# Will this change to a Trainium2 kernel pass its check?

The kernel runs 3 model parts in a row (tinyllama, hgrn, minicpm2) on the 8 cores of one Trainium2 chip. It is written with Tile and Bass and kept as a source tree under src/, which a build step joins into one file. The check builds it, runs it in the instruction-level simulator with the race detector on, and compares the outputs with a reference. The source before the change passes.

## The change

~~~diff
--- a/src/common/boxes.py
+++ b/src/common/boxes.py
@@ -1,23 +1,21 @@
 from src.common.arena import Buf
-from src.common.chunks import COUNT, HALF, HALVES, WIDTH
+from src.common.chunks import COUNT, HALF, WIDTH
 from src.common.types import BF16, CORES, F32, P
 HID_TILES = 8
 PLAN = [
     *[Buf(f"box{c}{i}", (P, CORES * 2 * WIDTH), BF16, "start", "end") for c in range(COUNT) for i in range(2)],
     *[Buf(f"row_box{c}{i}", (CORES, WIDTH), F32, "start", "end") for c in range(COUNT) for i in range(2)],
-    *[Buf(f"y_box{i}", (HALF, CORES, 2 * P), BF16, "start", "end") for i in range(HALVES)],
     Buf("hid_box", (P, CORES * HID_TILES * WIDTH), BF16, "start", "end"),
 ]
 class Boxes:
     def __init__(self, arena):
         self.wide = [[arena.take(f"box{c}{i}") for i in range(2)] for c in range(COUNT)]
         self.rows = [[arena.take(f"row_box{c}{i}") for i in range(2)] for c in range(COUNT)]
-        self.y = [arena.take(f"y_box{i}") for i in range(HALVES)]
         self.hid = arena.take("hid_box")
         self.turn, self.row_turn = [0] * COUNT, [0] * COUNT
     def all(self):
         pairs = [box for kind in (self.wide, self.rows) for pair in kind for box in pair]
-        return [box[:] for box in (*pairs, *self.y, self.hid)]
+        return [box[:] for box in (*pairs, self.hid)]
     def next(self, c, width=WIDTH, parts=2):
         box = self.wide[c][self.turn[c] % 2]
         self.turn[c] += 1
@@ -26,6 +24,12 @@
         box = self.rows[c][self.row_turn[c] % 2]
         self.row_turn[c] += 1
         return box[:]
+    def outputs(self):
+        n = CORES * 2 * P
+        flat = [self.hid[0:HALF, i * n : (i + 1) * n] for i in range(CORES * HID_TILES * WIDTH // n)]
+        spare, busy = self.wide[0][(self.turn[0] + 1) % 2], self.wide[1][(self.turn[1] + 1) % 2]
+        flat += [spare[0:HALF, 0:n], busy[0:HALF, n // 2 : n + n // 2]]
+        return [x.rearrange("p (r f) -> p r f", r=CORES) for x in flat]
     def hidden(self, first, tiles):
         lo, n = first * CORES * WIDTH, tiles * CORES * WIDTH
         return self.hid[:, lo : lo + n].rearrange("p (r i t) -> p r i t", r=CORES, i=tiles)
--- a/src/common/outputs.py
+++ b/src/common/outputs.py
@@ -1,16 +1,22 @@
+from src.common.arena import each
 from src.common.chunks import HALF, HALVES, WIDTH
 from src.common.types import BF16, P
-def send(kit, c, y, tok, out):
-    nc = kit.nc
-    ps = kit.bank("tr", [HALF, HALVES, 2, P], dtype=BF16)
-    for i in range(HALVES):
-        for j in range(2):
-            nc.tensor.transpose(ps[:, i, j, :], y[:, j, i * HALF : (i + 1) * HALF], kit.consts.ident[:])
-    nc.scalar.copy(tok[:], ps[:].rearrange("p i j f -> p i (j f)"))
-    owners = out.shape[-1] // (2 * P)
-    for i, got in enumerate(kit.boxes.y):
-        kit.line.gather(got[:], tok[:, i, :], "R p f -> S p R f")
+PLAN = [b for layer in range(2) for b in each(f"y_tok{layer}_", (HALF, HALVES, 2 * P), BF16, "h_close", "m_close")]
+class Outputs:
+    def __init__(self, kit):
+        self.kit, self.places = kit, kit.boxes.outputs()
+    def turn(self, layer, c, y):
+        nc = self.kit.nc
+        tok = self.kit.take(f"y_tok{layer}_{c}")
+        ps = self.kit.bank("tr", [HALF, HALVES, 2, P], dtype=BF16)
+        for i in range(HALVES):
+            for j in range(2):
+                nc.tensor.transpose(ps[:, i, j, :], y[:, j, i * HALF : (i + 1) * HALF], self.kit.consts.ident[:])
+        nc.scalar.copy(tok[:], ps[:].rearrange("p i j f -> p i (j f)"))
+        return tok
+    def store(self, c, i, tok, out):
+        got, owners = self.places.pop(0), out.shape[-1] // (2 * P)
+        self.kit.line.gather(got, tok[:, i, :], "R p f -> S p R f")
         lo = c * WIDTH + i * HALF
-        store = nc.sync.dma_start(out=out[lo : lo + HALF, :].rearrange("p (r f) -> p r f", r=owners), in_=got[:, 0:owners, :])
-    return store
+        self.kit.nc.sync.dma_start(out=out[lo : lo + HALF, :].rearrange("p (r f) -> p r f", r=owners), in_=got[:, 0:owners, :])
 
--- a/src/hgrn/close.py
+++ /dev/null
@@ -1,4 +0,0 @@
-from src.common import outputs
-def store(kit, c):
-    return outputs.send(kit, c, kit.kept["h_y"][c], kit.take(f"h_y_tok{c}"), kit.outs[1])
-
--- a/src/hgrn/enter.py
+++ b/src/hgrn/enter.py
@@ -1,17 +1,21 @@
 from src.common import norms
 from src.common.exchange import ROWS
 from src.common.types import ACT
-def run(kit, c):
+def prepare(kit, c):
     nc = kit.nc
     y = kit.kept["t_y"][c]
-    gy, sq, ss = (kit.take(f"h_{name}{c}") for name in ("gy", "sq0", "ss0"))
+    gy, sq = kit.take(f"h_gy{c}"), kit.take(f"h_sq0{c}")
     nc.scalar.activation(sq[:], y[:], ACT.Square)
     for j in range(2):
         nc.vector.tensor_scalar_mul(gy[:, j, :], y[:, j, :], kit.vectors.col("h_g_a", j))
+    kit.kept["h_ready"] = (gy, sq)
+def send(kit, c):
+    (gy, sq), ss = kit.kept.pop("h_ready"), kit.take(f"h_ss0{c}")
     norms.square_sums(kit, [sq[:, j, :] for j in range(2)], ss[:])
     gy_all, ss_all = kit.boxes.next(c), kit.boxes.next_row(c)
+    kit.line.gather(gy_all, gy[:])
+    landed = kit.line.last
     kit.line.gather(ss_all, ss[:], ROWS)
-    kit.line.gather(gy_all, gy[:])
     kit.kept.setdefault("h_in", []).append((gy_all, ss_all))
-    return kit.line.last
+    return landed
 
--- a/src/hgrn/oproj.py
+++ b/src/hgrn/oproj.py
@@ -13,7 +13,7 @@
     got = kit.boxes.next(c)[0:CT]
     kit.line.gather(got, kit.kept["h_mixT"][c][:])
     kit.kept.setdefault("h_mix_all", []).append(got)
-def run(kit, c, after=None):
+def run(kit, c):
     nc = kit.nc
     w, mix, y = kit.kept["h_w_o"], kit.kept["h_mix_all"][c], kit.kept["t_y"][c]
     t = mix.shape[-1]
@@ -25,10 +25,10 @@
         nc.vector.scalar_tensor_tensor(x1[:, j, :], ps[:, j, :], kit.vectors.col("h_b_o", j), y[:, j, :], ALU.add, ALU.add)
         nc.vector.tensor_scalar_mul(gx[:, j, :], x1[:, j, :], kit.vectors.col("h_g_m", j))
     nc.scalar.activation(sq[:], x1[:], ACT.Square)
+    gx_all, ss_all = kit.boxes.next(c), kit.boxes.next_row(c)
+    kit.line.gather(gx_all, gx[:])
     norms.square_sums(kit, [sq[:, j, :] for j in range(2)], ss[:])
-    gx_all, ss_all = kit.boxes.next(c), kit.boxes.next_row(c)
     kit.line.gather(ss_all, ss[:], ROWS)
-    kit.line.gather(gx_all, gx[:], after=after)
     kit.kept.setdefault("h_x1", []).append(x1)
     kit.kept.setdefault("h_feed", []).append((gx_all, ss_all))
 
--- a/src/hgrn/plan.py
+++ b/src/hgrn/plan.py
@@ -9,24 +9,23 @@
     Buf("h_w_o", (CT, 2 * CORES, OWN), BF16, "t_attend", "h_mix"),
     *weights.bufs("h_w_gate", KT, HID, 1, "t_attend", "h_ffn"),
     *weights.bufs("h_w_up", KT, HID, 1, "t_attend", "h_ffn"),
-    *weights.bufs("h_w_down", CORES * len(HID_TILES), OWN, 1, "h_project", "h_ffn"),
+    *weights.bufs("h_w_down", CORES * len(HID_TILES), OWN, 1, "h_project", "h_close"),
     Buf("h_half_bias", (CT, 2), F32, "start", "h_mix"),
-    *each("h_gy", (P, 2, WIDTH), BF16, "t_ffn1", "h_project"),
-    *each("h_sq0", (P, 2, WIDTH), BF16, "t_ffn1", "h_project"),
-    *each("h_ss0", (1, WIDTH), F32, "t_ffn1", "h_project"),
+    *each("h_gy", (P, 2, WIDTH), BF16, "t_ffn1", "h_mix"),
+    *each("h_sq0", (P, 2, WIDTH), BF16, "t_ffn1", "h_mix"),
+    *each("h_ss0", (1, WIDTH), F32, "t_ffn1", "h_mix"),
     *each("h_rstd0_col", (HALF, HALVES), F32, "h_project", "h_mix"),
     *each("h_rstd0", (P, WIDTH), F32, "h_project", "h_mix"),
     *[Buf(f"h_{name}{m}", (CT, 3 if name == "pre" else 1, WIDTH), F32, "h_project", "h_mix") for m in range(2) for name in SCRATCH],
     *[b for m in range(2) for b in each(f"h_trail{m}_", (CT, 1, WIDTH), F32, "h_project", "h_mix")],
     *each("h_mixT", (CT, 2, WIDTH), BF16, "h_project", "h_mix"),
     *each("h_x1", (P, 2, WIDTH), F32, "h_mix", "h_close"),
-    *each("h_sq", (P, 2, WIDTH), BF16, "h_mix", "h_mix"),
+    *each("h_sq", (P, 2, WIDTH), BF16, "h_mix", "h_ffn"),
     *each("h_gx", (P, 2, WIDTH), BF16, "h_mix", "h_ffn"),
     *each("h_ss", (1, WIDTH), F32, "h_mix", "h_ffn"),
     *each("h_rstd_col", (HALF, HALVES), F32, "h_ffn", "h_ffn"),
     *each("h_rstd", (P, WIDTH), F32, "h_ffn", "h_ffn"),
-    *each("h_hid", (P, len(HID_TILES), WIDTH), BF16, "h_ffn", "h_ffn"),
-    *each("h_y", (P, 2, WIDTH), BF16, "h_ffn", "m_ffn"),
-    *each("h_y_tok", (HALF, HALVES, OWN), BF16, "m_attend", "m_ffn"),
+    *each("h_hid", (P, len(HID_TILES), WIDTH), BF16, "h_ffn", "h_close"),
+    *each("h_y", (P, 2, WIDTH), BF16, "h_ffn", "m_close"),
 ]
 
--- a/src/hgrn/project.py
+++ b/src/hgrn/project.py
@@ -16,17 +16,20 @@
     rstd, mixT = kit.take(f"h_rstd0{c}"), kit.take(f"h_mixT{c}")
     factors = norms.Factors(kit, ss_all[0:OWNERS, :], kit.take(f"h_rstd0_col{c}"), rstd, D)
     kit.kept.setdefault("h_mixT", []).append(mixT)
-    return [lambda m=m: tile(kit, c, m, gy_all, factors, mixT) for m in range(2)]
-def tile(kit, c, m, gy_all, factors, mixT):
+    banks = {}
+    out = []
+    for m in range(2):
+        out += [lambda m=m, i=i: group(kit, m, i, gy_all, factors, banks) for i in (2, 1, 0)]
+        out.append(lambda m=m: scan(kit, c, m, [banks.pop((m, i)) for i in range(3)], rstd, mixT))
+    return out
+def group(kit, m, i, gy_all, factors, banks):
     w = kit.kept["h_w_yuf"]
-    ps = [kit.bank("acc", [CT, mixT.shape[-1]]) for _ in range(3)]
-    if m == 0:
+    if m == 0 and i == 2:
         factors.sums()
-    for i in (2, 1, 0):
-        accumulate(kit.nc, ps[i][:], [(w.at(k, i * CH + m * CT, CT), gy_all[:, k // 2, k % 2, :]) for k in range(KT)])
-        if m == 0 and i == 2:
-            factors.spread()
-    scan(kit, c, m, ps, factors.out, mixT)
+    ps = banks[m, i] = kit.bank("acc", [CT, factors.out.shape[-1]])
+    accumulate(kit.nc, ps[:], [(w.at(k, i * CH + m * CT, CT), gy_all[:, k // 2, k % 2, :]) for k in range(KT)])
+    if m == 0 and i == 2:
+        factors.spread()
 def scan(kit, c, m, ps, rstd, mixT):
     nc = kit.nc
     pre, side, keep, lose, feed = (kit.arena.again(f"h_{name}{m}") for name in ("pre", "side", "keep", "lose", "feed"))
--- a/src/minicpm2/attention.py
+++ b/src/minicpm2/attention.py
@@ -1,7 +1,7 @@
 from src.common import softmax
 from src.common.types import BF16, P
 from src.minicpm2.config import E, G, HEADS, PAIRS, PAST, POS_TILES
-def run(kit):
+def scores(kit):
     nc = kit.nc
     qb, kT = kit.kept.pop("m_qb"), kit.kept.pop("m_kT")
     s = kit.bank("wide", [HEADS, 1024])
@@ -17,9 +17,10 @@
         nc.tensor.transpose(ps[:, slot, :], p[:, j * P : (j + 1) * P], kit.consts.ident[0:HEADS, 0:HEADS])
     nc.vector.tensor_copy(pT[:, 0 : POS_TILES + 1, :], ps[:])
     nc.vector.tensor_mul(diag[:, 0, :], kit.consts.ident[0:HEADS, 0:HEADS], p[:, PAST : PAST + 1].to_broadcast([HEADS, HEADS]))
-    mix(kit, pT, diag)
-def mix(kit, pT, diag):
+    kit.kept["m_weights"] = (pT, diag)
+def mix(kit):
     nc = kit.nc
+    pT, diag = kit.kept.pop("m_weights")
     values = kit.kept["m_v_sb"][:].rearrange("p b n -> p (b n)")
     ps = kit.bank("acc", [P, 3, HEADS])
     nc.tensor.matmul(ps[:, 0:2, :], kit.kept["m_v_rep"][:], diag[:], start=True, stop=False)
--- a/src/minicpm2/oproj.py
+++ b/src/minicpm2/oproj.py
@@ -6,7 +6,7 @@
 def loads(kit):
     kit.kept["m_w_o"] = w = kit.take("m_w_o")
     return [whole(w, kit.ins["minicpm2_w_o"].rearrange("(g e) n -> e g n", e=E))]
-def run(kit, after=None):
+def run(kit):
     nc = kit.nc
     w, mix, part, got = kit.kept.pop("m_w_o"), kit.take("m_mix"), kit.take("m_part"), kit.boxes.next(COUNT - 1, B, KT)
     one = kit.bank("acc", [E, B * G])
@@ -16,7 +16,7 @@
     for m in range(KT):
         accumulate(nc, ps[:, m, :], [(w[:, g, m * P : (m + 1) * P], mix[:, :, g]) for g in range(G)])
     nc.scalar.copy(part[:], ps[:])
-    kit.line.gather(got, part[:], after=after)
+    kit.line.gather(got, part[:])
     kit.kept["m_x1"] = x1 = kit.take("m_x1")
     add_parts(kit, got, kit.kept["m_x"], x1[:])
 def add_parts(kit, got, x, out):
--- a/src/minicpm2/plan.py
+++ b/src/minicpm2/plan.py
@@ -17,7 +17,7 @@
     Buf("m_rot", (P, P), BF16, "start", "m_qkv"),
     Buf("m_pick", (P, E), BF16, "start", "m_mix"),
     Buf("m_spread", (B, HEADS), BF16, "start", "m_attend"),
-    Buf("m_qb", (P, (PAIRS + 1) * HEADS), BF16, "h_close", "m_attend"),
+    Buf("m_qb", (P, (PAIRS + 1) * HEADS), BF16, "h_ffn", "m_attend"),
     Buf("m_sq", (P, KT, B), BF16, "m_qkv", "m_ffn"),
     Buf("m_xg", (P, KT, B), F32, "m_qkv", "m_qkv"),
     Buf("m_h", (P, KT, B), BF16, "m_qkv", "m_qkv"),
@@ -30,7 +30,7 @@
     Buf("m_top", (HEADS, 1), F32, "m_attend", "m_attend"),
     Buf("m_sum", (HEADS, 1), F32, "m_attend", "m_attend"),
     Buf("m_pT", (P, POS_TILES + 3, HEADS), BF16, "m_attend", "m_attend"),
-    Buf("m_diag", (HEADS, 2, HEADS), BF16, "h_close", "m_attend"),
+    Buf("m_diag", (HEADS, 2, HEADS), BF16, "h_ffn", "m_attend"),
     Buf("m_halves", (P, HEADS), BF16, "m_attend", "m_mix"),
     Buf("m_mix", (E, B, G), BF16, "m_mix", "m_mix"),
     Buf("m_part", (P, KT, B), BF16, "m_mix", "m_ffn"),
--- a/src/schedule.py
+++ b/src/schedule.py
@@ -1,13 +1,13 @@
-from src.common import boxes, consts, steps, workspace
+from src.common import boxes, consts, outputs, steps, workspace
 from src.common.arena import Arena
 from src.common.banks import Banks
 from src.common.chunks import COUNT
 from src.common.evac import Evac
 from src.common.exchange import Line
 from src.common.kit import Kit
+from src.common.outputs import Outputs
 from src.common.stream import Stream
 from src.common.types import PE
-from src.hgrn import close as h_close
 from src.hgrn import enter as h_enter
 from src.hgrn import ffn as h_ffn
 from src.hgrn import oproj as h_oproj
@@ -23,7 +23,6 @@
 from src.minicpm2 import qkv as m_qkv
 from src.minicpm2 import setup as m_setup
 from src.tinyllama import attention as t_attention
-from src.tinyllama import close as t_close
 from src.tinyllama import embed as t_embed
 from src.tinyllama import ffn as t_ffn
 from src.tinyllama import oproj as t_oproj
@@ -31,7 +30,7 @@
 from src.tinyllama import qkv as t_qkv
 from src.tinyllama import vectors as t_vectors
 def run(tc, ins, outs):
-    plan = [*consts.PLAN, *workspace.PLAN, *boxes.PLAN, *t_plan.PLAN, *h_plan.PLAN, *m_plan.PLAN]
+    plan = [*consts.PLAN, *workspace.PLAN, *boxes.PLAN, *outputs.PLAN, *t_plan.PLAN, *h_plan.PLAN, *m_plan.PLAN]
     with tc.sbuf_pool(name="arena", bufs=1) as sbuf, tc.psum_pool(name="banks", bufs=1) as psum:
         arena = Arena(sbuf, plan)
         mail = boxes.Boxes(arena)
@@ -71,46 +70,54 @@
     for c in range(COUNT):
         mark = t_oproj.run(kit, c)
     push(late[6:] + t_ffn.down_loads(kit), after=mark)
-    steps.run(t_ffn.gate_up(kit, 0).wave_steps(4))
-    second = t_ffn.gate_up(kit, 1)
-    tail = second.steps()
-    steps.run(tail[:1])
+    wave = t_ffn.gate_up(kit, 0).wave_steps(4)
+    steps.run(wave[:1])
     push(h_project.loads(kit) + h_oproj.loads(kit) + h_ffn.loads(kit))
-    steps.run(t_ffn.down(kit, 0))
-    second.hold = h_enter.run(kit, 0)
-    steps.run(tail[1:])
-    push(m_cache.key_loads(kit))
-    steps.run(t_ffn.down(kit, 1))
+    steps.run(wave[1:])
 def second_layer(kit):
     push = kit.stream.push
-    push(h_ffn.down_loads(kit))
+    ahead = t_ffn.gate_up(kit, 1)
+    tail = ahead.steps()
+    steps.run(tail[:1])
+    steps.run(t_ffn.down(kit, 0))
+    h_enter.prepare(kit, 0)
+    steps.run(tail[1:2])
+    ahead.hold = h_enter.send(kit, 0)
+    steps.run(tail[2:])
+    push(h_ffn.down_loads(kit) + m_cache.key_loads(kit) + m_qkv.loads(kit))
     steps.run(h_project.steps(kit, 0))
     h_oproj.send(kit, 0)
-    h_enter.run(kit, 1)
-    stored = t_close.store(kit, 0)
-    h_oproj.run(kit, 0, after=stored)
+    steps.run(t_ffn.down(kit, 1))
+    h_enter.prepare(kit, 1)
+    h_oproj.run(kit, 0)
+    h_enter.send(kit, 1)
+    m_cache.turn_keys(kit, Evac(kit.nc), range(0, 4))
     steps.run(h_project.steps(kit, 1))
     h_oproj.send(kit, 1)
-    push(m_qkv.loads(kit) + m_cache.value_loads(kit))
-    steps.run(h_ffn.gate_up(kit, 0).steps())
-    stored = t_close.store(kit, 1)
-    h_oproj.run(kit, 1)
-    m_cache.turn_keys(kit, Evac(kit.nc))
+    push(m_cache.value_loads(kit))
     m_setup.blanks(kit)
     m_qkv.double(kit)
-    second = h_ffn.gate_up(kit, 1)
-    second.hold = stored
-    steps.run(second.steps())
+    steps.run(h_ffn.gate_up(kit, 0).steps())
+    h_oproj.run(kit, 1)
     steps.run(h_ffn.down(kit, 0))
+    m_cache.turn_keys(kit, Evac(kit.nc), range(4, 12))
+    steps.run(h_ffn.gate_up(kit, 1).steps())
+    push(m_oproj.loads(kit) + m_ffn.loads(kit))
     steps.run(h_ffn.down(kit, 1))
-    push(m_oproj.loads(kit) + m_ffn.loads(kit))
 def third_layer(kit):
     m_qkv.enter(kit)
+    done = Outputs(kit)
+    toks = [[done.turn(layer, c, kit.kept[name][c]) for c in range(COUNT)] for layer, name in enumerate(("t_y", "h_y"))]
     m_qkv.run(kit)
-    m_attention.run(kit)
-    stored = h_close.store(kit, 0)
-    m_oproj.run(kit, after=stored)
+    m_attention.scores(kit)
+    for c in range(COUNT):
+        for i in range(2):
+            done.store(c, i, toks[0][c], kit.outs[0])
+    m_attention.mix(kit)
+    m_oproj.run(kit)
+    for c in range(COUNT):
+        for i in range(2):
+            done.store(c, i, toks[1][c], kit.outs[1])
     m_ffn.run(kit)
-    h_close.store(kit, 1)
     m_close.run(kit)
 
--- a/src/tinyllama/close.py
+++ /dev/null
@@ -1,4 +0,0 @@
-from src.common import outputs
-def store(kit, c):
-    return outputs.send(kit, c, kit.kept["t_y"][c], kit.take(f"t_y_tok{c}"), kit.outs[0])
-
--- a/src/tinyllama/oproj.py
+++ b/src/tinyllama/oproj.py
@@ -29,10 +29,10 @@
     nc.scalar.activation(sq[:], ps[:], ACT.Square)
     for j in range(2):
         nc.vector.tensor_scalar_mul(gx[:, j, :], ps[:, j, :], kit.vectors.col("t_g_m", j))
+    gx_all, ss_all = kit.boxes.next(c), kit.boxes.next_row(c)
+    kit.line.gather(gx_all, gx[:])
     norms.square_sums(kit, [sq[:, j, :] for j in range(2)], ss[:])
-    gx_all, ss_all = kit.boxes.next(c), kit.boxes.next_row(c)
     kit.line.gather(ss_all, ss[:], ROWS)
-    kit.line.gather(gx_all, gx[:])
     kit.kept.setdefault("t_x1", []).append(x1)
     kit.kept.setdefault("t_feed", []).append((gx_all, ss_all))
     return first
--- a/src/tinyllama/plan.py
+++ b/src/tinyllama/plan.py
@@ -35,9 +35,8 @@
     *each("t_rstd", (P, WIDTH), F32, "t_ffn", "t_ffn1"),
     *weights.bufs("t_w_gate", KT, HID, GU_PARTS, "start", "t_ffn1"),
     *weights.bufs("t_w_up", KT, HID, GU_PARTS, "start", "t_ffn1"),
-    *weights.bufs("t_w_down", CORES * len(HID_TILES), OWN, 2, "start", "t_ffn1"),
-    *each("t_hid", (P, len(HID_TILES), WIDTH), BF16, "t_ffn", "t_ffn1"),
-    *each("t_y", (P, 2, WIDTH), BF16, "t_ffn1", "h_mix"),
-    *each("t_y_tok", (HALF, HALVES, OWN), BF16, "h_project", "h_mix"),
+    *weights.bufs("t_w_down", CORES * len(HID_TILES), OWN, 2, "start", "h_project"),
+    *each("t_hid", (P, len(HID_TILES), WIDTH), BF16, "t_ffn", "h_project"),
+    *each("t_y", (P, 2, WIDTH), BF16, "t_ffn", "m_close"),
 ]
 
~~~

## Review

The change moves output gathers into reused boxes, shifts plan lifetimes and reorders gathers. This listing is to show which files of src/ exist, so that the arena and the files behind the schedule can be opened.

~~~text
$ wc -l src/*
    1 src/NAME
  206 src/build.py
   49 src/common/arena.py
   11 src/common/banks.py
   31 src/common/boxes.py
   10 src/common/chunks.py
   57 src/common/consts.py
   19 src/common/epochs.py
   10 src/common/evac.py
   18 src/common/exchange.py
   63 src/common/glu.py
   34 src/common/kit.py
   10 src/common/matmul.py
   39 src/common/norms.py
   15 src/common/outputs.py
   24 src/common/rope.py
    7 src/common/softmax.py
    9 src/common/steps.py
   32 src/common/stream.py
    8 src/common/types.py
   24 src/common/weights.py
   15 src/common/workspace.py
    3 src/hgrn/close.py
   19 src/hgrn/config.py
   16 src/hgrn/enter.py
   24 src/hgrn/ffn.py
   33 src/hgrn/oproj.py
   31 src/hgrn/plan.py
   45 src/hgrn/project.py
    7 src/hgrn/vectors.py
    8 src/main.py
   43 src/minicpm2/attention.py
   24 src/minicpm2/cache.py
   15 src/minicpm2/close.py
   27 src/minicpm2/config.py
   50 src/minicpm2/ffn.py
   26 src/minicpm2/oproj.py
   48 src/minicpm2/plan.py
   65 src/minicpm2/qkv.py
   19 src/minicpm2/setup.py
  115 src/schedule.py
   34 src/tinyllama/attention.py
    3 src/tinyllama/close.py
   21 src/tinyllama/config.py
   32 src/tinyllama/embed.py
   31 src/tinyllama/ffn.py
   38 src/tinyllama/oproj.py
   42 src/tinyllama/plan.py
   44 src/tinyllama/qkv.py
    2 src/tinyllama/vectors.py
 1557 total
~~~

The listing showed src/common/arena.py at 49 lines as the place of memory. How does the arena turn the first and last names of a Buf into offsets, and what does take do when lifetimes overlap?

~~~text
$ cat -n src/common/arena.py | sed -n '1,49p'
1	from dataclasses import dataclass
2	from concourse import mybir
3	from src.common.chunks import COUNT
4	from src.common.epochs import INDEX
5	ALIGN = 64
6	LIMIT = 207 * 1024
7	@dataclass(frozen=True)
8	class Buf:
9	    name: str
10	    shape: tuple
11	    dtype: object
12	    born: str
13	    dies: str
14	    @property
15	    def bytes(self):
16	        n = mybir.dt.size(self.dtype)
17	        for extent in self.shape[1:]:
18	            n *= extent
19	        return -(-n // ALIGN) * ALIGN
20	    def meets(self, other):
21	        return INDEX[self.born] <= INDEX[other.dies] and INDEX[other.born] <= INDEX[self.dies]
22	def each(name, shape, dtype, born, dies):
23	    return [Buf(f"{name}{c}", shape, dtype, born, dies) for c in range(COUNT)]
24	def pack(bufs):
25	    at, placed = {}, []
26	    for b in sorted(bufs, key=lambda b: (INDEX[b.born] - INDEX[b.dies], -b.bytes)):
27	        taken = sorted((at[p.name], at[p.name] + p.bytes) for p in placed if p.meets(b))
28	        spot = 0
29	        for lo, hi in taken:
30	            if spot + b.bytes <= lo:
31	                break
32	            spot = max(spot, hi)
33	        at[b.name] = spot
34	        placed.append(b)
35	    top = max(at[b.name] + b.bytes for b in bufs)
36	    assert top <= LIMIT, f"the plan needs {top} bytes a partition"
37	    return at
38	class Arena:
39	    def __init__(self, pool, bufs):
40	        self.pool, self.bufs, self.at = pool, {b.name: b for b in bufs}, pack(bufs)
41	        assert len(self.bufs) == len(bufs), "two buffers of one name"
42	    def take(self, name):
43	        b = self.bufs.pop(name)
44	        return self.pool.tile(list(b.shape), b.dtype, name=name, offset=self.at[name])
45	    def again(self, name):
46	        b = self.bufs[name]
47	        return self.pool.tile(list(b.shape), b.dtype, name=name, offset=self.at[name])
48	    def take_chunks(self, name, count):
49	        return [self.take(f"{name}{i}") for i in range(count)]
~~~

Nothing of src/schedule.py is yet printed beyond the diff. In which order do the layers run in the old source, and what does the top of run build?

~~~text
$ cat -n src/schedule.py | sed -n '32,111p'
32	from src.tinyllama import vectors as t_vectors
33	def run(tc, ins, outs):
34	    plan = [*consts.PLAN, *workspace.PLAN, *boxes.PLAN, *t_plan.PLAN, *h_plan.PLAN, *m_plan.PLAN]
35	    with tc.sbuf_pool(name="arena", bufs=1) as sbuf, tc.psum_pool(name="banks", bufs=1) as psum:
36	        arena = Arena(sbuf, plan)
37	        mail = boxes.Boxes(arena)
38	        kit = Kit(tc, tc.nc, ins, outs, arena, Banks(psum), Stream(tc), mail, Line(tc, mail.all()))
39	        with tc.manual_schedule(engines={PE}):
40	            first_loads(kit)
41	            first_layer(kit)
42	            second_layer(kit)
43	            third_layer(kit)
44	def first_loads(kit):
45	    push = kit.stream.push
46	    push(t_embed.loads(kit))
47	    kit.start()
48	    t_embed.small_loads(kit)
49	    push(t_qkv.loads(kit) + t_oproj.loads(kit))
50	    t_vectors.add(kit)
51	    h_vectors.add(kit)
52	    m_setup.vectors(kit)
53	def first_layer(kit):
54	    push = kit.stream.push
55	    t_embed.run(kit)
56	    t_qkv.run(kit)
57	    late = t_ffn.loads(kit)
58	    push(late[:6])
59	    kit.vectors.finish()
60	    h_project.biases(kit)
61	    m_setup.matrices(kit)
62	    t_attention.start(kit)
63	    t_attention.scores(kit, 0)
64	    t_attention.scores(kit, 1)
65	    t_attention.mix(kit, 0)
66	    t_attention.scores(kit, 2)
67	    t_attention.mix(kit, 1)
68	    t_oproj.send(kit, 0)
69	    t_attention.mix(kit, 2)
70	    t_oproj.send(kit, 1)
71	    for c in range(COUNT):
72	        mark = t_oproj.run(kit, c)
73	    push(late[6:] + t_ffn.down_loads(kit), after=mark)
74	    steps.run(t_ffn.gate_up(kit, 0).wave_steps(4))
75	    second = t_ffn.gate_up(kit, 1)
76	    tail = second.steps()
77	    steps.run(tail[:1])
78	    push(h_project.loads(kit) + h_oproj.loads(kit) + h_ffn.loads(kit))
79	    steps.run(t_ffn.down(kit, 0))
80	    second.hold = h_enter.run(kit, 0)
81	    steps.run(tail[1:])
82	    push(m_cache.key_loads(kit))
83	    steps.run(t_ffn.down(kit, 1))
84	def second_layer(kit):
85	    push = kit.stream.push
86	    push(h_ffn.down_loads(kit))
87	    steps.run(h_project.steps(kit, 0))
88	    h_oproj.send(kit, 0)
89	    h_enter.run(kit, 1)
90	    stored = t_close.store(kit, 0)
91	    h_oproj.run(kit, 0, after=stored)
92	    steps.run(h_project.steps(kit, 1))
93	    h_oproj.send(kit, 1)
94	    push(m_qkv.loads(kit) + m_cache.value_loads(kit))
95	    steps.run(h_ffn.gate_up(kit, 0).steps())
96	    stored = t_close.store(kit, 1)
97	    h_oproj.run(kit, 1)
98	    m_cache.turn_keys(kit, Evac(kit.nc))
99	    m_setup.blanks(kit)
100	    m_qkv.double(kit)
101	    second = h_ffn.gate_up(kit, 1)
102	    second.hold = stored
103	    steps.run(second.steps())
104	    steps.run(h_ffn.down(kit, 0))
105	    steps.run(h_ffn.down(kit, 1))
106	    push(m_oproj.loads(kit) + m_ffn.loads(kit))
107	def third_layer(kit):
108	    m_qkv.enter(kit)
109	    m_qkv.run(kit)
110	    m_attention.run(kit)
111	    stored = h_close.store(kit, 0)
~~~

pack in src/common/arena.py places buffers by declared lifetimes at fixed offsets, and src/schedule.py line 39 fixes the order of PE by hand. The arena takes its order from INDEX in src/common/epochs.py, whose lines are not yet printed. What is the order of the epochs, and is h_close, m_close or h_ffn in the list?

~~~text
$ grep -rnE . src/common/epochs.py
1:ORDER = (
2:    "start",
3:    "t_qkv",
4:    "t_attend",
5:    "t_mix",
6:    "t_ffn",
7:    "t_ffn1",
8:    "h_project",
9:    "h_mix",
10:    "h_ffn",
11:    "h_close",
12:    "m_qkv",
13:    "m_attend",
14:    "m_mix",
15:    "m_ffn",
16:    "m_close",
17:    "end",
18:)
19:INDEX = {name: i for i, name in enumerate(ORDER)}
~~~

The new schedule calls wave_steps, steps and hold of the gated layers; src/common/glu.py at 63 lines is likely their place. How many steps does steps return, and what does hold guard?

~~~text
$ cat -n src/common/glu.py | sed -n '1,63p'
1	from src.common import norms
2	from src.common.matmul import accumulate
3	from src.common.types import ACT, P
4	class GateUp:
5	    def __init__(self, kit, feed, weights, tiles, factors, hid, box):
6	        self.kit, self.feed, self.weights, self.tiles, self.factors, self.hid = kit, feed, weights, tiles, factors, hid
7	        self.box, self.hold = box, None
8	    def steps(self):
9	        return [lambda i=i: self.tile(i) for i in range(len(self.tiles))]
10	    def wave_steps(self, parts):
11	        return [*[lambda n=n: self.wave(n, parts) for n in range(parts)], self.settle]
12	    def wave(self, n, parts):
13	        nc, t = self.kit.nc, self.hid.shape[-1]
14	        if n == 0:
15	            self.banks = [self.kit.bank("acc", [P, 2, t]) for _ in self.tiles]
16	            self.factors.sums()
17	        lo, hi = len(self.feed) * n // parts, len(self.feed) * (n + 1) // parts
18	        for ps, (first, m) in zip(self.banks, self.tiles):
19	            for at, (k, rows, x) in enumerate(self.feed[lo:hi], lo):
20	                for half, w in enumerate(self.weights):
21	                    nc.tensor.matmul(ps[0:m, half, :], w.at(k, first, m, rows), x, start=at == half == 0, stop=at == len(self.feed) - 1, skip_group_check=True)
22	        if n == 0:
23	            self.factors.spread()
24	    def settle(self):
25	        for i, ps in enumerate(self.banks):
26	            self.leave(i, ps)
27	    def tile(self, i):
28	        nc, (lo, m), t = self.kit.nc, self.tiles[i], self.hid.shape[-1]
29	        if i == 0:
30	            self.factors.sums()
31	        ps = self.kit.bank("acc", [P, 2, t])
32	        for half, w in enumerate(self.weights):
33	            accumulate(nc, ps[0:m, half, :], [(w.at(k, lo, m, rows), x) for k, rows, x in self.feed])
34	        if i == 0:
35	            self.factors.spread()
36	        self.leave(i, ps)
37	    def leave(self, i, ps):
38	        nc, m, t = self.kit.nc, self.tiles[i][1], self.hid.shape[-1]
39	        both, act = self.kit.glu_work(i)
40	        nc.vector.tensor_mul(both[0:m], ps[0:m], self.factors.out[0:m].unsqueeze(1).to_broadcast([m, 2, t]))
41	        nc.scalar.activation(act[0:m], both[0:m, 0, :], ACT.Silu)
42	        nc.vector.tensor_mul(self.hid[0:m, i, :], act[0:m], both[0:m, 1, :])
43	        if i % 2:
44	            self.kit.line.gather(self.box[:, :, i - 1 : i + 1, :], self.hid[:, i - 1 : i + 1, :], after=self.hold)
45	class Down:
46	    def __init__(self, kit, box, w_down, tiles, x1, out):
47	        self.kit, self.box, self.w, self.tiles, self.x1, self.out = kit, box, w_down, tiles, x1, out
48	    def steps(self):
49	        pairs = range(0, len(self.tiles), 2)
50	        return [*[lambda i=i: self.pair(i) for i in pairs], self.leave]
51	    def pair(self, first):
52	        nc, t, last = self.kit.nc, self.out.shape[-1], len(self.tiles)
53	        if first == 0:
54	            self.ps = self.kit.bank("acc", [P, 2, t])
55	        for r in range(self.box.shape[1]):
56	            for i in range(first, min(first + 2, last)):
57	                m = self.tiles[i][1]
58	                for j in range(2):
59	                    begin, end = first == r == i == j == 0, r == self.box.shape[1] - 1 and i == last - 1
60	                    lhsT = self.w.at(r * last + i, j * P, P, m)
61	                    nc.tensor.matmul(self.ps[:, j, :], lhsT, self.box[0:m, r, i, :], start=begin, stop=end, skip_group_check=True)
62	    def leave(self):
63	        self.kit.nc.vector.tensor_add(self.out, self.ps[:], self.x1)
~~~

Where in src/ does gather run, where is hold set, and what are the sizes in the configuration of src/minicpm2?

~~~text
$ grep -rnE 'line\.(gather|last|cc)|boxes\.|\.hold|after=|hid_box|^(COUNT|HALF|HALVES|WIDTH|GU_PARTS|HID_TILES|HID|KT|B|OWN|T|D|E|G|HEADS|PAIRS|PAST|POS_TILES) ?=' src
src/minicpm2/config.py:2:B = 24
src/minicpm2/config.py:3:PAIRS = 12
src/minicpm2/config.py:4:D = 1536
src/minicpm2/config.py:5:KT = 12
src/minicpm2/config.py:6:G = 3
src/minicpm2/config.py:7:E = 64
src/minicpm2/config.py:8:PAST = 640
src/minicpm2/config.py:9:POS_TILES = 5
src/minicpm2/config.py:11:HEADS = B * G
src/minicpm2/config.py:12:HID = 480
src/minicpm2/config.py:13:HID_TILES = 4
src/minicpm2/ffn.py:44:    last, got = kit.take("m_last"), kit.boxes.next(0, B, KT)
src/minicpm2/ffn.py:49:    kit.line.gather(got, last[:])
src/minicpm2/qkv.py:23:    x = kit.boxes.next(COUNT - 1, B)
src/minicpm2/qkv.py:24:    kit.line.gather(x, kit.kept["h_y"][COUNT - 1][:, :, WIDTH - B : WIDTH])
src/minicpm2/oproj.py:9:def run(kit, after=None):
src/minicpm2/oproj.py:11:    w, mix, part, got = kit.kept.pop("m_w_o"), kit.take("m_mix"), kit.take("m_part"), kit.boxes.next(COUNT - 1, B, KT)
src/minicpm2/oproj.py:19:    kit.line.gather(got, part[:], after=after)
src/schedule.py:34:    plan = [*consts.PLAN, *workspace.PLAN, *boxes.PLAN, *t_plan.PLAN, *h_plan.PLAN, *m_plan.PLAN]
src/schedule.py:37:        mail = boxes.Boxes(arena)
src/schedule.py:73:    push(late[6:] + t_ffn.down_loads(kit), after=mark)
src/schedule.py:80:    second.hold = h_enter.run(kit, 0)
src/schedule.py:91:    h_oproj.run(kit, 0, after=stored)
src/schedule.py:102:    second.hold = stored
src/schedule.py:112:    m_oproj.run(kit, after=stored)
src/common/outputs.py:11:    for i, got in enumerate(kit.boxes.y):
src/common/outputs.py:12:        kit.line.gather(got[:], tok[:, i, :], "R p f -> S p R f")
src/common/stream.py:14:    def push(self, loads, after=None):
src/common/chunks.py:2:COUNT = 2
src/common/chunks.py:3:WIDTH = TOKENS // COUNT
src/common/chunks.py:4:HALF = 96
src/common/chunks.py:5:HALVES = WIDTH // HALF
src/common/boxes.py:4:HID_TILES = 8
src/common/boxes.py:9:    Buf("hid_box", (P, CORES * HID_TILES * WIDTH), BF16, "start", "end"),
src/common/boxes.py:16:        self.hid = arena.take("hid_box")
src/common/exchange.py:13:    def gather(self, dst, src, pattern=SPREAD, after=None):
src/common/types.py:8:PAIRS = ("core_a", "core_b")
src/common/glu.py:7:        self.box, self.hold = box, None
src/common/glu.py:44:            self.kit.line.gather(self.box[:, :, i - 1 : i + 1, :], self.hid[:, i - 1 : i + 1, :], after=self.hold)
src/tinyllama/config.py:2:D = 2048
(69 lines in all)
~~~

Hazard one: tail[1:2] may gather into hid_box while hold is still None. Hazard two: retimed arena lifetimes. Does t_ffn use one box for both chunks?

~~~text
$ cat -n src/tinyllama/ffn.py | sed -n '1,31p'
1	from src.common import glu, norms
2	from src.common.stream import Load
3	from src.common.types import CORES, P
4	from src.common.weights import Weights, rows, zipped
5	from src.tinyllama.config import D, GU_PARTS, HID_TILES, KT
6	def loads(kit):
7	    kit.kept["t_w_gu"] = pair = [Weights(kit, f"t_w_{name}", KT, GU_PARTS) for name in ("gate", "up")]
8	    return zipped(*[w.loads((0, rows(kit.ins[f"tinyllama_w_{name}"]))) for w, name in zip(pair, ("gate", "up"))])
9	def down_loads(kit):
10	    kit.kept["t_w_down"] = w = Weights(kit, "t_w_down", CORES * len(HID_TILES), 2)
11	    src = kit.ins["tinyllama_w_down"].rearrange("(r n) f -> n r f", r=CORES)
12	    out = []
13	    for part, tile in enumerate(w.tiles):
14	        by_core = tile[:].rearrange("p (r i) f -> p r i f", i=len(HID_TILES))
15	        cores = slice(part * CORES // 2, (part + 1) * CORES // 2)
16	        out.append(Load(tile, tuple((by_core[0:m, :, i, :], src[lo : lo + m, cores]) for i, (lo, m) in enumerate(HID_TILES))))
17	    return out
18	def gate_up(kit, c):
19	    gx_all, ss_all = kit.kept["t_feed"][c]
20	    rstd, hid = kit.take(f"t_rstd{c}"), kit.take(f"t_hid{c}")
21	    last, m = len(HID_TILES) - 1, HID_TILES[-1][1]
22	    kit.nc.gpsimd.memset(hid[m:P, last, :], 0.0)
23	    factors = norms.Factors(kit, ss_all, kit.take(f"t_rstd_col{c}"), rstd, D)
24	    feed = [(2 * r + j, P, gx_all[:, r, j, :]) for r in range(CORES) for j in range(2)]
25	    return glu.GateUp(kit, feed, kit.kept["t_w_gu"], HID_TILES, factors, hid, box(kit))
26	def box(kit):
27	    return kit.boxes.hidden(0, len(HID_TILES))
28	def down(kit, c):
29	    y = kit.take(f"t_y{c}")
30	    kit.kept.setdefault("t_y", []).append(y)
31	    return glu.Down(kit, box(kit), kit.kept["t_w_down"], HID_TILES, kit.kept["t_x1"][c][:], y[:]).steps()
~~~

The number of tiles in each gated layer decides which steps gather, since glu.py line 43 sends after odd tiles. What are HID_TILES, HID and GU_PARTS in the configurations of src/tinyllama and src/hgrn?

~~~text
$ grep -rnE '^(HID_TILES|HID|GU_PARTS|KT|CT|OWN|OWNERS|D|TOKENS|CORES|WIDTH|COUNT|SCRATCH|MOVES).*=' src
src/minicpm2/config.py:4:D = 1536
src/minicpm2/config.py:5:KT = 12
src/minicpm2/config.py:12:HID = 480
src/minicpm2/config.py:13:HID_TILES = 4
src/minicpm2/config.py:15:DEPTH = 0.194
src/minicpm2/config.py:16:OWNERS = 6
src/common/chunks.py:1:TOKENS = 384
src/common/chunks.py:2:COUNT = 2
src/common/chunks.py:3:WIDTH = TOKENS // COUNT
src/common/boxes.py:4:HID_TILES = 8
src/common/exchange.py:4:MOVES = 48
src/common/types.py:6:CORES = 8
src/tinyllama/config.py:2:D = 2048
src/tinyllama/config.py:3:KT = 16
src/tinyllama/config.py:6:HID = 704
src/tinyllama/config.py:7:OWN = 256
src/tinyllama/config.py:8:HID_TILES = ((0, 128), (128, 128), (256, 128), (384, 128), (512, 128), (640, 64))
src/tinyllama/config.py:11:GU_PARTS = 4
src/hgrn/config.py:2:D = 1536
src/hgrn/config.py:3:KT = 12
src/hgrn/config.py:4:OWNERS = 6
src/hgrn/config.py:5:OWN = 256
src/hgrn/config.py:7:CT = 96
src/hgrn/config.py:8:HID = 512
src/hgrn/config.py:9:HID_TILES = tuple((i * 128, 128) for i in range(4))
src/hgrn/plan.py:6:SCRATCH = ("pre", "side", "keep", "lose", "feed")
~~~

src/tinyllama/ffn.py lines 26 and 27 give both chunks the same six-tile hid_box region. glu.py line 44 reads hold when tile(1) runs, before schedule assigns it. Hazard one rests on the steps running in list order at trace time, and schedule.py calls steps.run for that. Does src/common/steps.py call each step at once, or does it defer or interleave them?

~~~text
$ cat -n src/common/steps.py | sed -n '1,9p'
1	def run(steps):
2	    for step in steps:
3	        step()
4	def weave(steps, at):
5	    out = []
6	    for i, step in enumerate(steps):
7	        out.append(step)
8	        out += at.get(i, [])
9	    return out
~~~

steps.run calls each step at once, so tile(1) reads hold as None. The new schedule passes a range to m_cache.turn_keys, while the change leaves src/minicpm2/cache.py alone. Does turn_keys accept a third argument, and may it be entered twice?

~~~text
$ cat -n src/minicpm2/cache.py | sed -n '1,24p'
1	from src.common.stream import whole
2	from src.common.types import BF16, P
3	from src.common.weights import Weights
4	from src.minicpm2.config import B, CACHE_PARTS, E, PAIRS, PAST, POS_TILES
5	def source(kit, which):
6	    return kit.ins[f"minicpm2_{which}_past"][:, 0].rearrange("b (p j) e -> p b (j e)", p=P)
7	def key_loads(kit):
8	    kit.kept["m_k_sb"] = w = Weights(kit, "m_k_sb", B, CACHE_PARTS)
9	    return w.loads((0, source(kit, "k")))
10	def value_loads(kit):
11	    kit.kept["m_v_sb"] = tile = kit.take("m_v_sb")
12	    return [whole(tile, source(kit, "v"))]
13	def turn_keys(kit, evac, pairs=range(PAIRS)):
14	    nc = kit.nc
15	    kT = kit.kept.get("m_kT")
16	    if kT is None:
17	        kT = kit.kept["m_kT"] = kit.take("m_kT")
18	    keys = kit.kept["m_k_sb"]
19	    for i in pairs:
20	        ps = kit.bank("tr", [P, POS_TILES, P], dtype=BF16)
21	        for j in range(POS_TILES):
22	            for half in range(2):
23	                nc.tensor.transpose(ps[E * half : E * half + E, j, :], keys.at(2 * i + half, j * E, E), kit.consts.ident[:])
24	        evac.copy(kT[:, i, 0:PAST], ps[:].rearrange("p j n -> p (j n)"))
~~~

The default argument at cache.py line 13 accepts the range. Pairs 0 to 3 of the keys are now turned earlier, before h_project.steps(1); pairs 4 to 11 follow h_ffn.down(0), and the key loads are now pushed behind h_ffn.down_loads. What births and deaths do m_kT, the key buffers and the other tiles have in src/minicpm2/plan.py?

~~~text
$ cat -n src/minicpm2/plan.py | sed -n '1,48p'
1	from src.common import weights
2	from src.common.arena import Buf
3	from src.common.types import BF16, CORES, F32, P
4	from src.minicpm2.config import B, CACHE_PARTS, D, E, G, HEADS, HID, HID_TILES, KT, PAIRS, PAST, POS_TILES
5	ROW = PAST + 1
6	QKV = G * 2 * E + 2 * E + E
7	PLAN = [
8	    *weights.bufs("m_k_sb", B, POS_TILES * E, CACHE_PARTS, "h_project", "h_ffn"),
9	    Buf("m_v_sb", (P, B, POS_TILES * E), BF16, "h_ffn", "m_attend"),
10	    Buf("m_kT", (P, PAIRS, ROW), BF16, "h_ffn", "m_attend"),
11	    Buf("m_w_once", (P, KT, (G + 2) * E), BF16, "h_mix", "h_ffn"),
12	    Buf("m_w_qkv", (P, KT, QKV), BF16, "h_ffn", "m_qkv"),
13	    Buf("m_w_o", (E, G, D), BF16, "h_ffn", "m_mix"),
14	    *weights.bufs("m_w_gate", KT, HID, 1, "h_close", "m_ffn"),
15	    *weights.bufs("m_w_up", KT, HID, 1, "h_close", "m_ffn"),
16	    Buf("m_w_down", (P, HID_TILES, D), BF16, "h_close", "m_ffn"),
17	    Buf("m_rot", (P, P), BF16, "start", "m_qkv"),
18	    Buf("m_pick", (P, E), BF16, "start", "m_mix"),
19	    Buf("m_spread", (B, HEADS), BF16, "start", "m_attend"),
20	    Buf("m_qb", (P, (PAIRS + 1) * HEADS), BF16, "h_close", "m_attend"),
21	    Buf("m_sq", (P, KT, B), BF16, "m_qkv", "m_ffn"),
22	    Buf("m_xg", (P, KT, B), F32, "m_qkv", "m_qkv"),
23	    Buf("m_h", (P, KT, B), BF16, "m_qkv", "m_qkv"),
24	    Buf("m_rstd_col", (B, 1), F32, "m_qkv", "m_qkv"),
25	    Buf("m_rstd", (P, B), F32, "m_qkv", "m_qkv"),
26	    Buf("m_raw", (P, G + 1, B), BF16, "m_qkv", "m_qkv"),
27	    Buf("m_v_new", (B, 2, E), BF16, "m_qkv", "m_attend"),
28	    Buf("m_v_rep", (HEADS, P), BF16, "m_qkv", "m_attend"),
29	    Buf("m_p", (HEADS, ROW), BF16, "m_attend", "m_attend"),
30	    Buf("m_top", (HEADS, 1), F32, "m_attend", "m_attend"),
31	    Buf("m_sum", (HEADS, 1), F32, "m_attend", "m_attend"),
32	    Buf("m_pT", (P, POS_TILES + 3, HEADS), BF16, "m_attend", "m_attend"),
33	    Buf("m_diag", (HEADS, 2, HEADS), BF16, "h_close", "m_attend"),
34	    Buf("m_halves", (P, HEADS), BF16, "m_attend", "m_mix"),
35	    Buf("m_mix", (E, B, G), BF16, "m_mix", "m_mix"),
36	    Buf("m_part", (P, KT, B), BF16, "m_mix", "m_ffn"),
37	    Buf("m_x1", (P, KT, B), F32, "m_mix", "m_close"),
38	    Buf("m_gx", (P, KT, B), BF16, "m_ffn", "m_ffn"),
39	    Buf("m_sq2", (P, KT, B), BF16, "m_ffn", "m_ffn"),
40	    Buf("m_rstd2", (B, 1), F32, "m_ffn", "m_ffn"),
41	    Buf("m_rstd_t", (P, B), F32, "m_ffn", "m_ffn"),
42	    Buf("m_both", (P, 2, HID_TILES, B), F32, "m_ffn", "m_ffn"),
43	    Buf("m_act", (P, HID_TILES, B), F32, "m_ffn", "m_ffn"),
44	    Buf("m_hid", (P, HID_TILES, B), BF16, "m_ffn", "m_ffn"),
45	    Buf("m_last", (P, KT, B), BF16, "m_ffn", "m_close"),
46	    Buf("m_y", (P, KT, B), BF16, "m_close", "end"),
47	    Buf("m_y_tok", (B, D), BF16, "m_close", "end"),
48	]
~~~

Now m_kT, born h_ffn, is taken before h_project(1) reads h_w_yuf. No line has yet shown the rest of the h lifetimes beyond the diff. Which buffers of src/hgrn/plan.py end at h_mix, and which are born at h_ffn?

~~~text
$ cat -n src/hgrn/plan.py | sed -n '1,31p'
1	from src.common import weights
2	from src.common.arena import Buf, each
3	from src.common.chunks import HALF, HALVES, WIDTH
4	from src.common.types import BF16, CORES, F32, P
5	from src.hgrn.config import CH, CT, D, HID, HID_TILES, KT, OWN
6	SCRATCH = ("pre", "side", "keep", "lose", "feed")
7	PLAN = [
8	    *weights.bufs("h_w_yuf", KT, 3 * CH, 1, "t_attend", "h_mix"),
9	    Buf("h_w_o", (CT, 2 * CORES, OWN), BF16, "t_attend", "h_mix"),
10	    *weights.bufs("h_w_gate", KT, HID, 1, "t_attend", "h_ffn"),
11	    *weights.bufs("h_w_up", KT, HID, 1, "t_attend", "h_ffn"),
12	    *weights.bufs("h_w_down", CORES * len(HID_TILES), OWN, 1, "h_project", "h_ffn"),
13	    Buf("h_half_bias", (CT, 2), F32, "start", "h_mix"),
14	    *each("h_gy", (P, 2, WIDTH), BF16, "t_ffn1", "h_project"),
15	    *each("h_sq0", (P, 2, WIDTH), BF16, "t_ffn1", "h_project"),
16	    *each("h_ss0", (1, WIDTH), F32, "t_ffn1", "h_project"),
17	    *each("h_rstd0_col", (HALF, HALVES), F32, "h_project", "h_mix"),
18	    *each("h_rstd0", (P, WIDTH), F32, "h_project", "h_mix"),
19	    *[Buf(f"h_{name}{m}", (CT, 3 if name == "pre" else 1, WIDTH), F32, "h_project", "h_mix") for m in range(2) for name in SCRATCH],
20	    *[b for m in range(2) for b in each(f"h_trail{m}_", (CT, 1, WIDTH), F32, "h_project", "h_mix")],
21	    *each("h_mixT", (CT, 2, WIDTH), BF16, "h_project", "h_mix"),
22	    *each("h_x1", (P, 2, WIDTH), F32, "h_mix", "h_close"),
23	    *each("h_sq", (P, 2, WIDTH), BF16, "h_mix", "h_mix"),
24	    *each("h_gx", (P, 2, WIDTH), BF16, "h_mix", "h_ffn"),
25	    *each("h_ss", (1, WIDTH), F32, "h_mix", "h_ffn"),
26	    *each("h_rstd_col", (HALF, HALVES), F32, "h_ffn", "h_ffn"),
27	    *each("h_rstd", (P, WIDTH), F32, "h_ffn", "h_ffn"),
28	    *each("h_hid", (P, len(HID_TILES), WIDTH), BF16, "h_ffn", "h_ffn"),
29	    *each("h_y", (P, 2, WIDTH), BF16, "h_ffn", "m_ffn"),
30	    *each("h_y_tok", (HALF, HALVES, OWN), BF16, "m_attend", "m_ffn"),
31	]
~~~

Worked through pack: m_kT, born h_ffn, does not meet h_pre0 and h_pre1, which end at h_mix; both first-fit behind h_w_down, so they likely share bytes. Open: how Tile treats that overlap, and the exact CH. Does the check stop in the build on this, or later on the hid_box race?

## Verdict

1. The change calls turn_keys for pairs 0 to 3 before h_project.steps(1). cache.py line 17 takes m_kT there, but minicpm2/plan.py line 10 still gives it birth h_ffn.
2. Before, turn_keys followed h_project(1).
3. arena.py lines 20 to 34 lets m_kT share bytes with h_pre, h_trail and the other h_project to h_mix buffers. h_w_down (32*256*2 = 16384 bytes) is placed before m_kT (12*641*2 = 15384, rounded to 15424). With CH likely 192, the gap left by h_w_yuf and h_w_o behind m_w_o is 13824+8192-9216 = 12800, too small, so m_kT follows h_w_down; h_pre0 and h_pre1 (2304 each) first-fit at the same place.
4. scan takes h_pre again for chunk 1 and likely waits for m_kT, which the last keys and attention use later; these follow h_project(1) on the hand-ordered PE. The slots likely wait in a cycle. How Tile treats the overlap was not read and is weighed as open.
5. tail[1:2] runs while hold is None (glu.py lines 7 and 44; steps.py calls at once). Both t_ffn chunks share hid_box, so a peer may still read in down(0): a race if the build passes.
6. The build likely finds the slot cycle first.

Forecast: deadlock.

## The check

~~~text
tile_stack_tinyllama_hgrn_minicpm2.py: 46 modules, 1415 lines
E   concourse.bass_interp.DeadlockException: Deadlock detected!
E   Tile m_w_gate.0_2398 (needed by I-3144, InstRemoteWaitInc from src/common/stream.py:24) is waiting for a slot of tag 'offset=79040 bytes=11520 bufs=1 align_bytes=32' of pool 'arena' (bufs=1); live tiles on the bytes of that tag's free slots: h_w_gate.0_853.
E   Tile m_w_up.0_2399 (needed by I-3149, InstRemoteWaitInc from src/common/stream.py:24) is waiting for a slot of tag 'offset=90560 bytes=11520 bufs=1 align_bytes=32' of pool 'arena' (bufs=1); live tiles on the bytes of that tag's free slots: h_w_gate.0_853, h_w_up.0_854.
E   Tile m_w_o_2397 (needed by I-3139, InstRemoteWaitInc from src/common/stream.py:24) is waiting for a slot of tag 'offset=110336 bytes=9216 bufs=1 align_bytes=32' of pool 'arena' (bufs=1); live tiles on the bytes of that tag's free slots: h_w_yuf.0_851.
E   Tile m_qb_1904 (needed by I-1905, InstMemset from src/minicpm2/setup.py:19) is waiting for a slot of tag 'offset=119552 bytes=1888 bufs=1 align_bytes=32' of pool 'arena' (bufs=1); live tiles on the bytes of that tag's free slots: h_w_yuf.0_851.
E   Tile m_diag_1906 (needed by I-1907, InstMemset from src/minicpm2/setup.py:19) is waiting for a slot of tag 'offset=121472 bytes=288 bufs=1 align_bytes=32' of pool 'arena' (bufs=1); live tiles on the bytes of that tag's free slots: h_w_yuf.0_851.
E   Tile m_kT_1726 (needed by I-1738, InstTensorCopy from src/common/evac.py:8) is waiting for a slot of tag 'offset=148736 bytes=15392 bufs=1 align_bytes=32' of pool 'arena' (bufs=1); live tiles on the bytes of that tag's free slots: h_trail0_0_1495, h_trail1_0_1550.
E   Tile tr85_1751 (needed by I-1752, InstMatmult from src/minicpm2/cache.py:23) is waiting for a slot of tag 'offset=14336 bytes=2048 bufs=1 align_bytes=32' of pool 'banks' (bufs=1); all of that tag's slots are held by tr83_1727.
E   If the tiles on a line above must be live at the same time, raise bufs= for their tag or give some of them another tag.
E   If tiles on the same bytes must be live at the same time, give one of them other bytes, for example with offset= or a larger ring window.
Core 0 deadlocked waiting for tile slot m_w_gate.0_2398 (space=SB, bytes=1474560, tag=Some("offset=79040 bytes=11520 bufs=1 align_bytes=32_arena_95")) in I-3144
Core 0 deadlocked waiting for tile slot m_w_up.0_2399 (space=SB, bytes=1474560, tag=Some("offset=90560 bytes=11520 bufs=1 align_bytes=32_arena_95")) in I-3149
Core 0 deadlocked waiting for tile slot m_w_o_2397 (space=SB, bytes=1179648, tag=Some("offset=110336 bytes=9216 bufs=1 align_bytes=32_arena_95")) in I-3139
Core 0 deadlocked waiting for tile slot m_qb_1904 (space=SB, bytes=241664, tag=Some("offset=119552 bytes=1888 bufs=1 align_bytes=32_arena_95")) in I-1905
Core 0 deadlocked waiting for tile slot m_diag_1906 (space=SB, bytes=36864, tag=Some("offset=121472 bytes=288 bufs=1 align_bytes=32_arena_95")) in I-1907
Core 0 deadlocked waiting for tile slot m_kT_1726 (space=SB, bytes=1970176, tag=Some("offset=148736 bytes=15392 bufs=1 align_bytes=32_arena_95")) in I-1738
Core 0 deadlocked waiting for tile slot tr85_1751 (space=PSUM, bytes=262144, tag=Some("offset=14336 bytes=2048 bufs=1 align_bytes=32_banks_98")) in I-1752
Core 0 deadlocked waiting for tile slot m_kT_1726 (space=SB, bytes=1970176, tag=Some("offset=148736 bytes=15392 bufs=1 align_bytes=32_arena_95")) in I-1750
(cores stuck: [0]; every core's waits and its program are in check.log)
1 failed
~~~

## Finding the cause

The build stopped on tile slots: m_kT waits for h_trail0_0 and h_trail1_0, and tr85 for tr83; the hid_box race is left unreached. In check.log, where do the waiting instructions of project.py stand, and for which instruction do they wait?

~~~text
$ grep -rnE 'h_trail|tr83|project.py:[0-9]+|h_rstd[01]_|h_w_o_' check.log
167:Core 0, ins I-1832, InstTensorTensor from src/hgrn/project.py:38 deadlocked waiting for instruction I-1799, InstTensorCopy from src/common/norms.py:39 to complete in instruction I-1832
168:Core 0, ins I-1832, InstTensorTensor from src/hgrn/project.py:38 deadlocked waiting for instruction I-1825, InstMatmult from src/common/matmul.py:4 to complete in instruction I-1832
169:Core 0, ins I-1832, InstTensorTensor from src/hgrn/project.py:38 deadlocked waiting for instruction I-1738, InstTensorCopy from src/common/evac.py:8 to start in instruction I-1832
170:Core 0, ins I-1833, InstTensorTensor from src/hgrn/project.py:38 deadlocked waiting for instruction I-1799, InstTensorCopy from src/common/norms.py:39 to complete in instruction I-1833
171:Core 0, ins I-1833, InstTensorTensor from src/hgrn/project.py:38 deadlocked waiting for instruction I-1812, InstMatmult from src/common/matmul.py:4 to complete in instruction I-1833
172:Core 0, ins I-1833, InstTensorTensor from src/hgrn/project.py:38 deadlocked waiting for instruction I-1738, InstTensorCopy from src/common/evac.py:8 to start in instruction I-1833
173:Core 0, ins I-1834, InstTensorTensor from src/hgrn/project.py:38 deadlocked waiting for instruction I-1795, InstMatmult from src/common/matmul.py:4 to complete in instruction I-1834
174:Core 0, ins I-1834, InstTensorTensor from src/hgrn/project.py:38 deadlocked waiting for instruction I-1799, InstTensorCopy from src/common/norms.py:39 to complete in instruction I-1834
175:Core 0, ins I-1834, InstTensorTensor from src/hgrn/project.py:38 deadlocked waiting for instruction I-1738, InstTensorCopy from src/common/evac.py:8 to start in instruction I-1834
176:Core 0, ins I-1835, InstActivation from src/hgrn/project.py:39 deadlocked waiting for instruction I-1832, InstTensorTensor from src/hgrn/project.py:38 to complete in instruction I-1835
177:Core 0, ins I-1835, InstActivation from src/hgrn/project.py:39 deadlocked waiting for instruction I-1738, InstTensorCopy from src/common/evac.py:8 to start in instruction I-1835
178:Core 0, ins I-1836, InstActivation from src/hgrn/project.py:40 deadlocked waiting for instruction I-1834, InstTensorTensor from src/hgrn/project.py:38 to complete in instruction I-1836
179:Core 0, ins I-1836, InstActivation from src/hgrn/project.py:40 deadlocked waiting for instruction I-1738, InstTensorCopy from src/common/evac.py:8 to start in instruction I-1836
180:Core 0, ins I-1837, InstTensorScalarPtr from src/hgrn/project.py:41 deadlocked waiting for instruction I-1836, InstActivation from src/hgrn/project.py:40 to complete in instruction I-1837
181:Core 0, ins I-1837, InstTensorScalarPtr from src/hgrn/project.py:41 deadlocked waiting for instruction I-1738, InstTensorCopy from src/common/evac.py:8 to start in instruction I-1837
182:Core 0, ins I-1838, InstTensorScalarPtr from src/hgrn/project.py:42 deadlocked waiting for instruction I-1836, InstActivation from src/hgrn/project.py:40 to complete in instruction I-1838
[cut]
~~~

The h_trail tiles belong to the scan in src/hgrn/project.py. When does scan of the second chunk read the h_trail tiles of the first, and on which engines?

~~~text
$ cat -n src/hgrn/project.py | sed -n '12,48p'
12	    kit.nc.vector.tensor_scalar(half[:], kit.vectors.cols[0:CT, c : c + 2], SHIFT, 0.5, ALU.add, ALU.mult)
13	    kit.kept["h_half_bias"] = half
14	def steps(kit, c):
15	    gy_all, ss_all = kit.kept["h_in"][c]
16	    rstd, mixT = kit.take(f"h_rstd0{c}"), kit.take(f"h_mixT{c}")
17	    factors = norms.Factors(kit, ss_all[0:OWNERS, :], kit.take(f"h_rstd0_col{c}"), rstd, D)
18	    kit.kept.setdefault("h_mixT", []).append(mixT)
19	    banks = {}
20	    out = []
21	    for m in range(2):
22	        out += [lambda m=m, i=i: group(kit, m, i, gy_all, factors, banks) for i in (2, 1, 0)]
23	        out.append(lambda m=m: scan(kit, c, m, [banks.pop((m, i)) for i in range(3)], rstd, mixT))
24	    return out
25	def group(kit, m, i, gy_all, factors, banks):
26	    w = kit.kept["h_w_yuf"]
27	    if m == 0 and i == 2:
28	        factors.sums()
29	    ps = banks[m, i] = kit.bank("acc", [CT, factors.out.shape[-1]])
30	    accumulate(kit.nc, ps[:], [(w.at(k, i * CH + m * CT, CT), gy_all[:, k // 2, k % 2, :]) for k in range(KT)])
31	    if m == 0 and i == 2:
32	        factors.spread()
33	def scan(kit, c, m, ps, rstd, mixT):
34	    nc = kit.nc
35	    pre, side, keep, lose, feed = (kit.arena.again(f"h_{name}{m}") for name in ("pre", "side", "keep", "lose", "feed"))
36	    trail = kit.take(f"h_trail{m}_{c}")
37	    for i in range(3):
38	        nc.vector.tensor_mul(pre[:, i, :], ps[i][:], rstd[0:CT])
39	    nc.scalar.activation(side[:, 0], pre[:, 0, :], ACT.Silu)
40	    nc.scalar.activation(keep[:, 0], pre[:, 2, :], ACT.Tanh, bias=kit.kept["h_half_bias"][:, m : m + 1], scale=0.5)
41	    nc.vector.tensor_scalar(lose[:, 0], keep[:, 0], -0.5, 0.5, ALU.mult, ALU.add)
42	    nc.vector.tensor_scalar(keep[:, 0], keep[:, 0], 0.5, 0.5, ALU.mult, ALU.add)
43	    nc.vector.scalar_tensor_tensor(feed[:, 0], pre[:, 1, :], kit.vectors.col("h_b_u", m, CT), lose[:, 0], ALU.add, ALU.mult)
44	    before = kit.kept.get(f"h_state{m}")
45	    start = 0.0 if before is None else before[:, 0, -1:]
46	    nc.vector.tensor_tensor_scan(trail[:, 0], keep[:, 0], feed[:, 0], start, ALU.mult, ALU.add)
47	    kit.kept[f"h_state{m}"] = trail
48	    nc.vector.tensor_mul(mixT[:, m, :], trail[:, 0], side[:, 0])
~~~

A cure could move the keys behind h_project(1) or give m_kT an earlier birth. Which lines of src/schedule.py now surround the calls of turn_keys, so that each is seen in its order against h_project and gate_up?

~~~text
$ grep -rnE 'turn_keys|h_project\.steps|h_oproj\.|h_enter\.|gate_up|\.down\(|hold|tail|blanks|double' src/schedule.py
73:    wave = t_ffn.gate_up(kit, 0).wave_steps(4)
75:    push(h_project.loads(kit) + h_oproj.loads(kit) + h_ffn.loads(kit))
79:    ahead = t_ffn.gate_up(kit, 1)
80:    tail = ahead.steps()
81:    steps.run(tail[:1])
82:    steps.run(t_ffn.down(kit, 0))
83:    h_enter.prepare(kit, 0)
84:    steps.run(tail[1:2])
85:    ahead.hold = h_enter.send(kit, 0)
86:    steps.run(tail[2:])
88:    steps.run(h_project.steps(kit, 0))
89:    h_oproj.send(kit, 0)
90:    steps.run(t_ffn.down(kit, 1))
91:    h_enter.prepare(kit, 1)
92:    h_oproj.run(kit, 0)
93:    h_enter.send(kit, 1)
94:    m_cache.turn_keys(kit, Evac(kit.nc), range(0, 4))
95:    steps.run(h_project.steps(kit, 1))
96:    h_oproj.send(kit, 1)
98:    m_setup.blanks(kit)
99:    m_qkv.double(kit)
100:    steps.run(h_ffn.gate_up(kit, 0).steps())
101:    h_oproj.run(kit, 1)
102:    steps.run(h_ffn.down(kit, 0))
103:    m_cache.turn_keys(kit, Evac(kit.nc), range(4, 12))
104:    steps.run(h_ffn.gate_up(kit, 1).steps())
106:    steps.run(h_ffn.down(kit, 1))
~~~

The log shows scan instructions I-1832 to I-1837 of project.py waiting for I-1738 of evac.py to start, and project.py line 46 reads the first chunk's trail in the second. The schedule lines show turn_keys at 94 directly before h_project(1) at 95. Does the build order the kernel when the first keys follow h_oproj.send(1)?

The message names m_kT_1726, whose slot is still covered by h_trail0_0 and h_trail1_0. src/schedule.py line 94, added by the change, turns four pairs of keys before h_project.steps(1) at line 95. m_kT is born at h_ffn in src/minicpm2/plan.py line 10, while the h_trail buffers end at h_mix, so pack may give them the same bytes. The scans of chunk 1 still read the h_trail tiles of chunk 0 (src/hgrn/project.py lines 44 to 46). Evacuation I-1738 waits for the m_kT slot; tr85 waits for tr83, so PE stays in the transposes of cache.py line 23; the matmuls of h_project(1) stand behind them on the hand-ordered PE, and the scan instructions I-1832 to I-1837 wait for I-1738. The cycle closes.

~~~diff
--- a/src/schedule.py
+++ b/src/schedule.py
@@ -91,9 +91,9 @@
     h_enter.prepare(kit, 1)
     h_oproj.run(kit, 0)
     h_enter.send(kit, 1)
-    m_cache.turn_keys(kit, Evac(kit.nc), range(0, 4))
     steps.run(h_project.steps(kit, 1))
     h_oproj.send(kit, 1)
+    m_cache.turn_keys(kit, Evac(kit.nc), range(0, 4))
     push(m_cache.value_loads(kit))
     m_setup.blanks(kit)
     m_qkv.double(kit)
~~~

The slot cycle over m_kT and h_trail should disappear and the build likely completes, because the scans of chunk 1 then precede the first keys. The run then likely stops on a race on hid_box, since tile(1) of the second t_ffn chunk gathers while hold is still None.

~~~text
tile_stack_tinyllama_hgrn_minicpm2.py: 46 modules, 1415 lines
E   concourse.bass_interp.WorkerRaceCondition: Worker process crashed during simulation: 6 (exit code 1), 8 (exit code 1)
E   Worker 6 raised bass_rust.RaceCondition: Multi-core race on hid_box_108: prior op issued by core 5, current op issued by core 7 (detected on core 5)
E   WRITE(hid_box_108) without proper synchronization with prior op READ(hid_box_108) which is core 5 PE instruction #1099, but this WRITE is only synchronized with core 5 PE instructions through #973.
E   Prior Instruction I-1132 :  PE Matmult out=[dt.float32@acc64_1102_set+192:[[384, 128], [1, 192]]] in=[dt.bfloat16@hid_box_108_set+8064:[[12288, 128], [1, 192]], dt.bfloat16@t_w_down.1_757_set+4736:[[6144, 128], [1, 128]]] start_tensor_calc=False stop_tensor_calc=False tile_size=(128, 128) tile_position=(0, 0) ldweights=False  layer=timed_kernel
E   Current Instruction I-1243 :  PL RemoteDMABroadcastHostgenTriggerAnt wait:S[DVE_88]>=113 out=[dt.bfloat16@hid_box_108_set:[[12288, 128], [1152, 8], [1, 384]]] in=[dt.bfloat16@t_hid1_1051_set:[[1152, 128], [1, 384]]] contiguous_bytes=768 remote_sem=134 remote_sem_name=collective_9_88 local_sem_update=SyncUpdate(sync_type='semaphore', id=196, ant_name='DMAHOSTGEN2_88', update_mode='sem-add-imm', update_value=16, update_reg=None) src_stride_d=0 src_stride_i=262144 src_stride_j=0 dst_stride_s=2304 dst_stride_i=262144 dst_stride_j=0 dim_i=128 dim_j=1 dst_shared=False cce=0 cce_dtype=0 replica_group_size=8 port_peer_only=False  layer=timed_kernel
E   Prior READ AP: PhysicalAccessPattern(ap=[[12288, 128], [1, 192]], offset=8064, dtype=dt.bfloat16, dynamic_ap_info=None, memref='hid_box_108', memsetref='hid_box_108_set', shape_register=None, bass_ap=None)
E   Current WRITE AP: PhysicalAccessPattern(ap=[[12288, 128], [1, 384]], offset=8064, dtype=dt.bfloat16, dynamic_ap_info=None, memref='hid_box_108', memsetref='hid_box_108_set', shape_register=None, bass_ap=None)
E   Shadow view of prior READ:1014
E   Shadow view of current WRITE:917
E   Prior Instruction Traceback:
E     File "test_sim_stack_tinyllama_hgrn_minicpm2.py", line 1161, in test_tile_stack_tinyllama_hgrn_minicpm2
E       _rtest()
E     File "test_sim_stack_tinyllama_hgrn_minicpm2.py", line 867, in test_tile_stack_tinyllama_hgrn_minicpm2
E       _ret = tile_stack_tinyllama_hgrn_minicpm2_kernel(tc, ins, outs)
E     File "src/main.py:8, in tile_stack_tinyllama_hgrn_minicpm2_kernel
E       schedule__run(tc, ins, outs)
E     File "src/schedule.py:41, in schedule__run
E       schedule__second_layer(kit)
E     File "src/schedule.py:82, in schedule__second_layer
E       common_steps__run(tinyllama_ffn__down(kit, 0))
E     File "src/common/steps.py:3, in common_steps__run
E       step()
E     File "src/common/glu.py:50, in <lambda>
E       return [*[lambda i=i: self.pair(i) for i in pairs], self.leave]
E     File "src/common/glu.py:61, in pair
E       nc.tensor.matmul(self.ps[:, j, :], lhsT, self.box[0:m, r, i, :], start=begin, stop=end, skip_group_check=True)
E   Current Instruction Traceback:
E     File "test_sim_stack_tinyllama_hgrn_minicpm2.py", line 1161, in test_tile_stack_tinyllama_hgrn_minicpm2
E       _rtest()
E     File "test_sim_stack_tinyllama_hgrn_minicpm2.py", line 867, in test_tile_stack_tinyllama_hgrn_minicpm2
E       _ret = tile_stack_tinyllama_hgrn_minicpm2_kernel(tc, ins, outs)
E     File "src/main.py:8, in tile_stack_tinyllama_hgrn_minicpm2_kernel
E       schedule__run(tc, ins, outs)
E     File "src/schedule.py:41, in schedule__run
E       schedule__second_layer(kit)
E     File "src/schedule.py:84, in schedule__second_layer
E       common_steps__run(tail[1:2])
E     File "src/common/steps.py:3, in common_steps__run
E       step()
E     File "src/common/glu.py:9, in <lambda>
...
E       trigger = self.tc.nc.gpsimd.remote_dma_broadcast_einops(
E     File "concourse/bass.py", line 830, in remote_dma_broadcast_einops
E   (The other workers' errors are in this exception's `raised`, and on stderr.)
1 failed
~~~

The build now completes, which answers the slot question; the run stops in a race on hid_box between tail[1:2] at schedule line 84 and a peer's down(0) matmul, as feared for hazard one. Does a hold taken from the gy gather, placed in prepare before tile(1), order the two?

The message names a WRITE into hid_box of core 5 by core 7, traced to src/schedule.py line 84, against core 5's matmul of t_ffn.down(kit, 0), traced to line 82. Both t_ffn chunks use the same hidden region (src/tinyllama/ffn.py lines 26 and 27). The old code set second.hold from h_enter.run before tail[1:], so the gathers followed gy of all cores, which is computed from y after down(0). The change runs tail[1:2] at line 84 and assigns ahead.hold at line 85; glu.py line 44 thus passes after=None for the first pair. Gathering gy already in prepare needs no PE work and gives the hold in time: tile(1) stays ahead of the square sums on PE, and the gy trigger stands before the held one in issue order.

~~~diff
--- a/src/hgrn/enter.py
+++ b/src/hgrn/enter.py
@@ -8,14 +8,14 @@
     nc.scalar.activation(sq[:], y[:], ACT.Square)
     for j in range(2):
         nc.vector.tensor_scalar_mul(gy[:, j, :], y[:, j, :], kit.vectors.col("h_g_a", j))
-    kit.kept["h_ready"] = (gy, sq)
+    gy_all = kit.boxes.next(c)
+    kit.line.gather(gy_all, gy[:])
+    kit.kept["h_ready"] = (gy_all, sq)
+    return kit.line.last
 def send(kit, c):
-    (gy, sq), ss = kit.kept.pop("h_ready"), kit.take(f"h_ss0{c}")
+    (gy_all, sq), ss = kit.kept.pop("h_ready"), kit.take(f"h_ss0{c}")
     norms.square_sums(kit, [sq[:, j, :] for j in range(2)], ss[:])
-    gy_all, ss_all = kit.boxes.next(c), kit.boxes.next_row(c)
-    kit.line.gather(gy_all, gy[:])
-    landed = kit.line.last
+    ss_all = kit.boxes.next_row(c)
     kit.line.gather(ss_all, ss[:], ROWS)
     kit.kept.setdefault("h_in", []).append((gy_all, ss_all))
-    return landed
 
--- a/src/schedule.py
+++ b/src/schedule.py
@@ -80,9 +80,9 @@
     tail = ahead.steps()
     steps.run(tail[:1])
     steps.run(t_ffn.down(kit, 0))
-    h_enter.prepare(kit, 0)
+    ahead.hold = h_enter.prepare(kit, 0)
     steps.run(tail[1:2])
-    ahead.hold = h_enter.send(kit, 0)
+    h_enter.send(kit, 0)
     steps.run(tail[2:])
     push(h_ffn.down_loads(kit) + m_cache.key_loads(kit) + m_qkv.loads(kit))
     steps.run(h_project.steps(kit, 0))
~~~

The race between tile(1) and down(0) on hid_box should disappear, since the trigger waits for gy of all cores. The kernel likely passes; what stays open is whether the first stores of outputs.py into hid_box are ordered behind a peer's h_ffn.down(1), and a race there would be the next message.

~~~text
tile_stack_tinyllama_hgrn_minicpm2.py: 46 modules, 1415 lines
Relative error of output 0 in the simulator: 4.725e-03
Relative error of output 1 in the simulator: 6.317e-03
Relative error of output 2 in the simulator: 6.108e-03
1 passed
~~~

The fix was run again with one part left out at a time (lines of the changed kernel):
- src/hgrn/enter.py:11: needed; without it: E   IndexError: too many indices for AP: access pattern is 3-dimensional, but 4 were indexed
- src/hgrn/enter.py:13: needed; without it: E   NameError: name 'gy_all' is not defined
- src/hgrn/enter.py:15: needed; without it: E   NameError: name 'gy' is not defined
- src/hgrn/enter.py:20: needed; without it: E   NameError: name 'landed' is not defined
- src/schedule.py:83: needed; without it: E   concourse.bass_interp.WorkerRaceCondition: Worker process crashed during simulation: 1 (exit code 1), 2 (exit code 1), 3 (exit code 1), 5 (exit code 1), 6 (exit code 1), 7 (exit code 1), 8 (exit c
- src/schedule.py:85: not needed, the check passes without it.
- src/schedule.py:94: needed; without it: E   concourse.bass_interp.DeadlockException: Deadlock detected!
- src/schedule.py:97: needed; without it: E   concourse.bass_interp.WorkerFailure: Worker process crashed during simulation: 1 (exit code 1), 2 (exit code 1), 3 (exit code 1), 4 (exit code 1), 5 (exit code 1), 6 (exit code 1), 7 (exit code 1)

What is left of the fix, which passes:

~~~diff
--- a/src/hgrn/enter.py
+++ b/src/hgrn/enter.py
@@ -8,14 +8,14 @@
     nc.scalar.activation(sq[:], y[:], ACT.Square)
     for j in range(2):
         nc.vector.tensor_scalar_mul(gy[:, j, :], y[:, j, :], kit.vectors.col("h_g_a", j))
-    kit.kept["h_ready"] = (gy, sq)
+    gy_all = kit.boxes.next(c)
+    kit.line.gather(gy_all, gy[:])
+    kit.kept["h_ready"] = (gy_all, sq)
+    return kit.line.last
 def send(kit, c):
-    (gy, sq), ss = kit.kept.pop("h_ready"), kit.take(f"h_ss0{c}")
+    (gy_all, sq), ss = kit.kept.pop("h_ready"), kit.take(f"h_ss0{c}")
     norms.square_sums(kit, [sq[:, j, :] for j in range(2)], ss[:])
-    gy_all, ss_all = kit.boxes.next(c), kit.boxes.next_row(c)
-    kit.line.gather(gy_all, gy[:])
-    landed = kit.line.last
+    ss_all = kit.boxes.next_row(c)
     kit.line.gather(ss_all, ss[:], ROWS)
     kit.kept.setdefault("h_in", []).append((gy_all, ss_all))
-    return landed
 
--- a/src/schedule.py
+++ b/src/schedule.py
@@ -80,7 +80,7 @@
     tail = ahead.steps()
     steps.run(tail[:1])
     steps.run(t_ffn.down(kit, 0))
-    h_enter.prepare(kit, 0)
+    ahead.hold = h_enter.prepare(kit, 0)
     steps.run(tail[1:2])
     ahead.hold = h_enter.send(kit, 0)
     steps.run(tail[2:])
@@ -91,9 +91,9 @@
     h_enter.prepare(kit, 1)
     h_oproj.run(kit, 0)
     h_enter.send(kit, 1)
-    m_cache.turn_keys(kit, Evac(kit.nc), range(0, 4))
     steps.run(h_project.steps(kit, 1))
     h_oproj.send(kit, 1)
+    m_cache.turn_keys(kit, Evac(kit.nc), range(0, 4))
     push(m_cache.value_loads(kit))
     m_setup.blanks(kit)
     m_qkv.double(kit)
~~~

## Why

In src/schedule.py the change turned the first keys before h_project.steps(1). The build deadlocked: evacuation I-1738 waited for m_kT's slot, on bytes of the live h_trail0_0 and h_trail1_0, which chunk 1's scans still read, while those scans waited for I-1738 to start. With the keys behind h_oproj.send(1) the build completed; restoring the early call beside the later one deadlocked again, tiles not printed.

The run then reported a race on hid_box: tail[1:2] gathered with hold still None against a peer's matmul of t_ffn.down(0). With hold set from the gy gather in prepare the check passed; without that line a race, its tile not printed, returned.

In the source before the change and in the version that passed, the first keys followed h_project.steps(1), and the first hid_box gather of t_ffn's second chunk was held on chunk 0's gy gather; the changed source had neither.

Read before the verdict: src/common/arena.py:1-49, src/schedule.py:32-111, src/common/glu.py:1-63, src/tinyllama/ffn.py:1-31, src/common/steps.py:1-9, src/minicpm2/cache.py:1-24, src/minicpm2/plan.py:1-48, src/hgrn/plan.py:1-31.
